# Will this change to a Trainium2 kernel pass its check?

The kernel runs 3 model parts in a row (vith, minicpm2, bitnet) on the 8 cores of one Trainium2 chip. It is written with Tile and Bass and kept as a source tree under src/, which a build step joins into one file. The check builds it, runs it in the instruction-level simulator with the race detector on, and compares the outputs with a reference. The source before the change passes.

## The change

~~~diff
--- a/src/bitnet/cache.py
+++ b/src/bitnet/cache.py
@@ -5,5 +5,6 @@
         ps = k.bank16(banks[i % len(banks)], 128, n * 128)
         for c in range(n):
             k.nc.tensor.transpose(ps[:, c * 128 : (c + 1) * 128], k.sb["b_kraw"][:, at + c, :], k.sb["ident"][:])
-        k.nc.any.tensor_copy(k.sb["b_kt"][:, at : at + n, :].rearrange("p c s -> p (c s)"), ps)
+        copy = k.nc.scalar.copy if i % 2 else k.nc.vector.tensor_copy
+        copy(k.sb["b_kt"][:, at : at + n, :].rearrange("p c s -> p (c s)"), ps)
 
--- a/src/main.py
+++ b/src/main.py
@@ -14,5 +14,6 @@
     arena = Arena(nc, consts.ENTRIES + vectors.ENTRIES + norm.ENTRIES + vith.ENTRIES + minicpm2.ENTRIES + bitnet.ENTRIES, STAGES)
     k = Kernel(tc, ins, outs, arena)
     k.dram = {"v_out": nc.dram_tensor("v_out", [512, 1280], BF16), "m_out": nc.dram_tensor("m_out", [512, 1536], BF16)}
-    run(k, Stream(k, vith.LOADS + minicpm2.LOADS + bitnet.LOADS))
+    with tc.manual_schedule():
+        run(k, Stream(k, vith.LOADS + minicpm2.LOADS + bitnet.LOADS))
 
--- a/src/vith/mlp.py
+++ b/src/vith/mlp.py
@@ -3,14 +3,23 @@
 from src.common.vectors import column
 from src.vith.config import HID_TILES, TILES
 def run(k):
-    nc, sb = k.nc, k.sb
+    nc, sb, tc = k.nc, k.sb, k.tc
     h = sb["v_hall"][:].rearrange("p r (t n) -> p r t n", n=OWN)
     b0 = column("vith_b_up").start
-    for m in range(HID_TILES):
-        ps = k.bank(m, 128, TOKENS)
-        for t in range(TILES):
-            nc.tensor.matmul(ps, lhsT=sb["v_wup"][:, t, m * 128 : (m + 1) * 128], rhs=h[:, :, t, :], start=t == 0, stop=t == TILES - 1)
-        nc.scalar.activation(sb["v_hid"][:, m, :], ps, FN.Gelu_apprx_tanh, bias=sb["vec"][:, b0 + m : b0 + m + 1])
+    full, empty = tc.alloc_semaphore("up_full"), tc.alloc_semaphore("up_empty")
+    done = {
+        (full, HID_TILES): [sb["v_wup"], sb["v_hall"]],
+        (empty, HID_TILES): [sb["v_hid"], sb["vec"], *k.banks[0:HID_TILES]],
+    }
+    done = {key: [t[:] for t in ts] for key, ts in done.items()}
+    with tc.tile_critical(name="v_up", done=done):
+        for m in range(HID_TILES):
+            ps = k.bank(m, 128, TOKENS)
+            for t in range(TILES):
+                mm = nc.tensor.matmul(ps, lhsT=sb["v_wup"][:, t, m * 128 : (m + 1) * 128], rhs=h[:, :, t, :], start=t == 0, stop=t == TILES - 1)
+            mm.then_inc(full, 1)
+            nc.scalar.wait_ge(full, m + 1)
+            nc.scalar.activation(sb["v_hid"][:, m, :], ps, FN.Gelu_apprx_tanh, bias=sb["vec"][:, b0 + m : b0 + m + 1]).then_inc(empty, 1)
     partial.project(
         k, sb["v_part"][:], TILES, lambda s, m: sb["v_wdown"][:, s, m * 128 : (m + 1) * 128], lambda s: sb["v_hid"][:, s, :], HID_TILES, (5, 6, 7, 0, 1, 2)
     )
~~~

## Review

The diff wraps the up-projection of src/vith/mlp.py in a tile_critical with two semaphores; the call of partial.project after it stays as it was. What does the source of src/main.py set up around run, and in which order do the loads come?

~~~text
$ cat -n src/main.py | sed -n '1,60p'
1	from src.bitnet import plan as bitnet
2	from src.common import consts, norm, vectors
3	from src.common.arena import Arena
4	from src.common.hw import BF16
5	from src.common.kernel import Kernel
6	from src.common.stream import Stream
7	from src.minicpm2 import plan as minicpm2
8	from src.schedule import STAGES, run
9	from src.vith import plan as vith
10	def input_shard_spec():
11	    return {**vith.SHARDS, **minicpm2.SHARDS, **bitnet.SHARDS}
12	def tile_stack_vith_minicpm2_bitnet_kernel(tc, ins, outs):
13	    nc = tc.nc
14	    arena = Arena(nc, consts.ENTRIES + vectors.ENTRIES + norm.ENTRIES + vith.ENTRIES + minicpm2.ENTRIES + bitnet.ENTRIES, STAGES)
15	    k = Kernel(tc, ins, outs, arena)
16	    k.dram = {"v_out": nc.dram_tensor("v_out", [512, 1280], BF16), "m_out": nc.dram_tensor("m_out", [512, 1536], BF16)}
17	    run(k, Stream(k, vith.LOADS + minicpm2.LOADS + bitnet.LOADS))
~~~

The lines of src/main.py import STAGES and run from src/schedule.py, and line 17 calls run with a Stream of loads; they do not show the order of the stages. In which order does src/schedule.py run the stages, and which of them follow the up-projection?

~~~text
$ cat -n src/schedule.py | sed -n '1,60p'
1	from src.bitnet import attention as b_attention, cache as b_cache, down as b_down, mlp as b_mlp, norms as b_norms, oproj as b_oproj, qkv as b_qkv, tables as b_tables
2	from src.common import consts, vectors
3	from src.vith import attention as v_attention, embed, mlp as v_mlp, norms as v_norms, oproj as v_oproj, output as v_output, qkv as v_qkv
4	from src.minicpm2 import attention as m_attention, mlp as m_mlp, norms as m_norms, oproj as m_oproj, output as m_output, qkv as m_qkv, tables as m_tables
5	STAGES = ["start", "v_norm1", "v_qkv", "v_attn", "v_oproj", "v_norm2", "v_mlp", "v_end", "m_norm1", "m_qkv", "m_attn", "m_oproj", "m_norm2", "m_mlp", "m_end", "b_norm1", "b_qkv", "b_attn", "b_oproj", "b_norm2", "b_mlp", "b_down", "end"]
6	def run(k, stream):
7	    embed.load(k)
8	    embed.load_vectors(k)
9	    vectors.load(k, k.nc.scalar)
10	    consts.build(k)
11	    stream.issue("start")
12	    m_tables.load(k, k.nc.scalar)
13	    m_tables.build(k)
14	    b_tables.load(k, k.nc.scalar)
15	    b_tables.build(k)
16	    embed.turn(k, 0)
17	    vectors.turn(k, 3)
18	    v_norms.first(k)
19	    stream.issue("v_norm1")
20	    m_tables.turn(k, 4)
21	    v_qkv.run(k)
22	    v_attention.run(k)
23	    v_oproj.run(k)
24	    v_norms.second(k)
25	    stream.issue("v_norm2")
26	    v_mlp.run(k)
27	    v_output.finish(k)
28	    stream.issue("v_end")
29	    m_norms.first(k)
30	    stream.issue("m_norm1")
31	    b_cache.turn(k, 0, 32, (4, 5, 6, 7))
32	    v_output.store(k)
33	    m_qkv.run(k)
34	    m_attention.run(k)
35	    stream.issue("m_attn")
36	    m_oproj.run(k)
37	    b_cache.turn(k, 32, 60, (4, 5, 6, 7))
38	    m_norms.second(k)
39	    stream.issue("m_norm2")
40	    m_mlp.run(k)
41	    m_output.finish(k)
42	    stream.issue("m_end")
43	    b_norms.first(k)
44	    m_output.store(k)
45	    b_norms.slices(k)
46	    b_qkv.run(k)
47	    b_attention.run(k)
48	    b_oproj.run(k)
49	    b_norms.second(k)
50	    b_mlp.run(k)
51	    b_down.run(k)
~~~

In src/schedule.py line 24 calls v_norms.second, line 26 v_mlp.run, line 27 v_output.finish, and STAGES has v_norm2 before v_mlp. The diff puts all of run under tc.manual_schedule with one tile_critical inside. Where do the libraries define manual_schedule and tile_critical?

~~~text
$ grep -rnE 'manual_schedule|tile_critical|alloc_semaphore' lib/concourse
(library or docs, not printed)
~~~

In src/schedule.py line 26 calls v_mlp.run and line 27 v_output.finish; the diff's critical section lists its tiles in done. Which other places in src use HID_TILES, v_hid, v_hall, v_wup or k.banks, and how many tiles does HID_TILES stand for?

~~~text
$ grep -rnE 'HID_TILES|v_hid|v_hall|v_wup|banks|def bank|tile_critical|semaphore|OWN =|TOKENS =|TILES =' src
src/minicpm2/config.py:3:TILES = WIDTH // 128
src/minicpm2/config.py:8:HID_TILES = 4
src/minicpm2/mlp.py:3:from src.minicpm2.config import HID, HID_TILES, TILES
src/minicpm2/mlp.py:7:    for m in range(HID_TILES):
src/minicpm2/mlp.py:18:        k, sb["m_part"][:], TILES, lambda s, m: sb["m_wdown"][:, s, m * 128 : (m + 1) * 128], lambda s: sb["m_hid"][:, s, :], HID_TILES, (4, 5, 6, 7, 0, 1)
src/minicpm2/plan.py:3:from src.minicpm2.config import DIM, HEADS, HID, HID_TILES, TILES, WIDTH
src/minicpm2/plan.py:13:    ("m_wgate", (128, TILES, HID * HID_TILES), BF16, "v_norm2", "m_mlp"),
src/minicpm2/plan.py:14:    ("m_wup", (128, TILES, HID * HID_TILES), BF16, "v_end", "m_mlp"),
src/minicpm2/plan.py:15:    ("m_wdown", (HID, HID_TILES, WIDTH), BF16, "v_end", "m_mlp"),
src/minicpm2/plan.py:40:    ("m_hid", (HID, HID_TILES, TOKENS), BF16, "m_mlp", "m_mlp"),
src/common/partial.py:2:def project(k, part, tiles, lhs, rhs, steps, banks):
src/common/partial.py:6:        ps = k.bank(banks[m % len(banks)], 128, TOKENS)
src/common/arena.py:34:        self.banks = [nc.alloc_psum_tensor(f"bank{i}", [128, 512], F32) for i in range(8)]
src/common/rows.py:2:def turn(k, out, y, banks):
src/common/rows.py:4:    for b, lo in zip(banks, range(0, tiles, 8)):
src/common/exchange.py:19:def sum_slots(k, rs, banks, width):
src/common/exchange.py:21:    for b, lo in zip(banks, range(0, width, 512)):
src/common/residual.py:4:def add(k, x, rs, banks, scale=1.0, bias=None, out=None):
src/common/residual.py:9:    for ps, lo, n in exchange.sum_slots(k, rs, banks, tiles * OWN):
src/common/hw.py:9:TOKENS = 512
src/common/hw.py:10:OWN = TOKENS // CORES
src/common/kernel.py:6:        self.banks = arena.banks
src/common/kernel.py:7:    def bank(self, i, rows, cols, row0=0, col0=0):
src/common/kernel.py:8:        return self.banks[i][row0 : row0 + rows, col0 : col0 + cols]
src/common/kernel.py:9:    def bank16(self, i, rows, cols, row0=0, col0=0):
src/common/kernel.py:10:        view = self.banks[i][row0 : row0 + rows, :].bitcast(BF16)
src/vith/config.py:3:TILES = WIDTH // 128
src/vith/config.py:8:HID_TILES = HIDDEN // 128
src/vith/mlp.py:4:from src.vith.config import HID_TILES, TILES
src/vith/mlp.py:7:    h = sb["v_hall"][:].rearrange("p r (t n) -> p r t n", n=OWN)
src/vith/mlp.py:9:    for m in range(HID_TILES):
src/vith/mlp.py:12:            nc.tensor.matmul(ps, lhsT=sb["v_wup"][:, t, m * 128 : (m + 1) * 128], rhs=h[:, :, t, :], start=t == 0, stop=t == TILES - 1)
src/vith/mlp.py:13:        nc.scalar.activation(sb["v_hid"][:, m, :], ps, FN.Gelu_apprx_tanh, bias=sb["vec"][:, b0 + m : b0 + m + 1])
src/vith/mlp.py:15:        k, sb["v_part"][:], TILES, lambda s, m: sb["v_wdown"][:, s, m * 128 : (m + 1) * 128], lambda s: sb["v_hid"][:, s, :], HID_TILES, (5, 6, 7, 0, 1, 2)
src/vith/plan.py:3:from src.vith.config import DIM, HEADS, HIDDEN, HID_TILES, MINE, TILES, WIDTH
src/vith/plan.py:15:    ("v_wup", (128, TILES, HIDDEN), BF16, "start", "v_mlp"),
src/vith/plan.py:16:    ("v_wdown", (128, HID_TILES, WIDTH), BF16, "start", "v_mlp"),
src/vith/plan.py:23:    ("v_hall", (128, CORES, TILES * OWN), BF16, "v_norm1", "v_mlp"),
src/vith/plan.py:34:    ("v_hid", (128, HID_TILES, TOKENS), BF16, "v_mlp", "v_mlp"),
src/vith/plan.py:49:    Load("v_wup", _whole("v_wup"), _rows("vith_w_up"), "start"),
(57 lines in all)
~~~

The grep for v_hid and banks shows src/vith/mlp.py line 15 hands banks 5, 6, 7, 0, 1, 2 to partial.project; HID_TILES is HIDDEN // 128, without a value yet. The grep in lib pointed to manual_schedule at tile_rust.pyi 667 and tile_critical at 849. What does manual_schedule demand of a kernel?

~~~text
$ cat -n lib/concourse/tile_rust.pyi | sed -n '660,739p'
(library or docs, not printed)
~~~

tile_rust.pyi 667 gives the signature of manual_schedule, without its demands; line 734 says alloc_semaphore serves a kernel's own protocol. Which pages of docs say what a tile_critical with done waits for on entry, what later readers and writers wait for, and what order manual_schedule keeps?

~~~text
$ grep -rnE 'done=|done map|manual_schedule|nc\.any|critical section' docs
(library or docs, not printed)
~~~

The grep pointed to docs/trainium-docs/programming-models/02-tile.md, lines 118 to 207, on sections and manual schedules. It also showed that a manual region refuses nc.any where it orders an engine the operation could use. What does a section with done wait for on entry, what rules bind the listed tiles, and when does a manual region fail?

~~~text
$ cat -n docs/trainium-docs/programming-models/02-tile.md | sed -n '132,210p'
(library or docs, not printed)
~~~

02-tile.md 151 to 207 showed: with done, each body instruction waits for what came earlier on its own tensors, and later code that depends on how the body used a listed tile waits for the listed value; tensors that alloc_sbuf_tensor_at put on shared bytes under different names are ordered outside the body and at its edges; a manual region holds its engines to the written order and refuses nc.any if it orders an engine that the operation could take. Hazards: a leftover any, a lost wait on banks or bytes, a cyclic order. Where does src use any, pools, placements or engine waits?

~~~text
$ grep -rnE '\bany\b|getattr|tile_pool|pool\.|alloc_|add_manual_dep|issue_after|no_sync_barrier|no_dep|high_priority|wait_|then_inc|collective|strict_bb|TileQueue|engines?\b' src
src/minicpm2/tables.py:4:def load(k, engine):
src/minicpm2/tables.py:11:            engine.dma_start(k.sb["m_trig"][at : at + OWN_A, c, :, 0:32], head[r])
src/minicpm2/tables.py:12:            engine.dma_start(k.sb["m_trig"][at + OWN_A : at + OWN, c, :, 0:32], rest[r])
src/common/arena.py:32:        self.slab = nc.alloc_sbuf_tensor("arena", [128, (top - nc.sbuf_base) // 2], BF16)
src/common/arena.py:33:        self.sb = {e[0]: nc.alloc_sbuf_tensor_at(e[0], list(e[1]), e[2], offset=at[e[0]]) for e in entries}
src/common/arena.py:34:        self.banks = [nc.alloc_psum_tensor(f"bank{i}", [128, 512], F32) for i in range(8)]
src/common/vectors.py:17:def load(k, engine):
src/common/vectors.py:22:        engine.dma_start(rows[c.start : c.stop, 0:width], k.ins[name][:].rearrange("(r w) -> r w", w=width))
src/common/exchange.py:3:    with k.tc.collective(replica_groups=GROUP, shared_outs=[out], sems=1) as cc:
src/common/exchange.py:6:        cc.wait_inc(got, n, acquire=[out])
src/common/exchange.py:8:    with k.tc.collective(replica_groups=GROUP, shared_outs=[out], sems=1) as cc:
src/common/exchange.py:11:        cc.wait_inc(got, n, acquire=[out])
src/common/exchange.py:14:    with k.tc.collective(replica_groups=GROUP, shared_outs=[out], sems=1) as cc:
src/common/exchange.py:18:        cc.wait_inc(got, n, acquire=[out])
src/common/exchange.py:29:    with k.tc.collective(replica_groups=GROUP, shared_outs=[out], sems=1) as cc:
src/common/exchange.py:32:        cc.wait_inc(got, n, acquire=[out])
src/build.py:6:module's names by string (globals(), getattr on a module), assignments to another module's names.
src/build.py:51:            ours = ours or isinstance(n, ast.Import) and any(a.name.split(".")[0] == "src" for a in n.names)
src/build.py:52:            if ours and (n not in self.tree.body or getattr(n, "level", 0)):
src/build.py:84:        local = lambda name: any(name in s for s in scopes)
src/build.py:85:        at = f"{path_of(self.name)}:{getattr(n, 'lineno', 0)}"
src/build.py:116:            outer = [*a.defaults, *filter(None, a.kw_defaults), *getattr(n, "decorator_list", ())]
src/build.py:117:            outer += [x for x in (*(y.annotation for y in args), getattr(n, "returns", None)) if x]
src/build.py:177:        return any(x == b or (x not in seen and needs(x, b, seen)) for x in LOADED[a].strong - {a})
src/build.py:185:            if x not in begun and (x in m.strong or not any(needs(x, y, set()) for y in begun - set(order))):
src/bitnet/tables.py:3:def load(k, engine):
src/bitnet/tables.py:6:            engine.dma_start(k.sb["b_trig"][at : at + 64, c : c + 1], k.ins[name][:, :].rearrange("o e -> e o"))
src/bitnet/cache.py:8:        k.nc.any.tensor_copy(k.sb["b_kt"][:, at : at + n, :].rearrange("p c s -> p (c s)"), ps)
~~~

The grep over src found any on an engine in src/bitnet/cache.py line 8, which the diff replaces, no tile pools, and wait_inc in src/common/exchange.py lines 6, 11, 18 and 32. Placements stand in src/common/arena.py 32 to 34. Which engines and banks does the exchange use, and can a written order block across cores?

~~~text
$ cat -n src/common/exchange.py | sed -n '1,40p'
1	from src.common.hw import ALU, CORES, F32, GROUP
2	def gather(k, out, mine):
3	    with k.tc.collective(replica_groups=GROUP, shared_outs=[out], sems=1) as cc:
4	        (got,) = cc.sems
5	        n = cc.remote_dma_broadcast_einops(out, mine, remote_sem=got, repeat="R p f -> S p R f")
6	        cc.wait_inc(got, n, acquire=[out])
7	def swap(k, out, parts):
8	    with k.tc.collective(replica_groups=GROUP, shared_outs=[out], sems=1) as cc:
9	        (got,) = cc.sems
10	        n = cc.remote_dma_broadcast_einops(out, parts, remote_sem=got, rearrange="R p S f -> S p R f")
11	        cc.wait_inc(got, n, acquire=[out])
12	def rows_everywhere(k, out, mine, split):
13	    a = CORES * split
14	    with k.tc.collective(replica_groups=GROUP, shared_outs=[out], sems=1) as cc:
15	        (got,) = cc.sems
16	        n = cc.remote_dma_broadcast_einops(out[0:a, :], mine[0:split, :], remote_sem=got, repeat="R p f -> S (R p) f")
17	        n += cc.remote_dma_broadcast_einops(out[a:, :], mine[split:, :], remote_sem=got, repeat="R p f -> S (R p) f")
18	        cc.wait_inc(got, n, acquire=[out])
19	def sum_slots(k, rs, banks, width):
20	    out = []
21	    for b, lo in zip(banks, range(0, width, 512)):
22	        n = min(512, width - lo)
23	        ps = k.bank(b, 128, n)
24	        for r in range(CORES):
25	            k.nc.tensor.matmul(ps, lhsT=k.sb["ident"][:], rhs=rs[:, r, lo : lo + n], start=r == 0, stop=r == CORES - 1)
26	        out.append((ps, lo, n))
27	    return out
28	def _swap_rows(k, out, calls):
29	    with k.tc.collective(replica_groups=GROUP, shared_outs=[out], sems=1) as cc:
30	        (got,) = cc.sems
31	        n = sum(cc.remote_dma_broadcast_einops(dst, src, remote_sem=got, rearrange=p) for dst, src, p in calls)
32	        cc.wait_inc(got, n, acquire=[out])
33	def sequences_to_owner(k, mine, qkv, q_cols, kv_cols):
34	    q_end = CORES * q_cols
35	    q = mine[:, 0:q_end].rearrange("a (r f) -> a r f", r=CORES)
36	    kv = mine[:, q_end:].rearrange("a (c r f) -> a c r f", c=2, r=CORES)
37	    _swap_rows(k, mine, [
38	        (q, qkv[:, 0:q_cols], "R (S a) f -> S a R f"),
39	        (kv, qkv[:, q_cols:].rearrange("n (c f) -> n c f", c=2), "R (S a) c f -> S a c R f"),
40	    ])
~~~

In src/common/exchange.py sum_slots, lines 19 to 27, matmuls into the caller's banks on nc.tensor, and each collective is written with its wait_inc after its send, as in lines 3 to 6. Which tiles share bytes is decided where src/common/arena.py places them, seen in the last grep at lines 32 to 34. Under which names does src/common/arena.py place v_wup, v_hall and v_hid?

~~~text
$ cat -n src/common/arena.py | sed -n '1,40p'
1	from concourse import mybir
2	from src.common.hw import BF16, F32
3	ALIGN = 64
4	SPARE = 1024
5	def bytes_of(shape, dtype):
6	    n = mybir.dt.size(dtype)
7	    for d in shape[1:]:
8	        n *= d
9	    return -(-n // ALIGN) * ALIGN
10	def lay(entries, stages, base, limit):
11	    spans = []
12	    for order, (name, shape, dtype, first, last) in enumerate(entries):
13	        a, b = stages.index(first), stages.index(last)
14	        assert a <= b, name
15	        spans.append((name, bytes_of(shape, dtype), a, b, order))
16	    placed, out = [], {}
17	    for name, size, a, b, _ in sorted(spans, key=lambda s: (-(s[3] - s[2]) * s[1], s[4])):
18	        at = base
19	        for lo, hi in sorted((lo, hi) for lo, hi, c, d in placed if not (d < a or b < c)):
20	            if lo - at >= size:
21	                break
22	            at = max(at, hi)
23	        assert at + size <= limit, f"{name}: no room for {size} bytes"
24	        placed.append((at, at + size, a, b))
25	        out[name] = at
26	    return out, max(hi for _, hi, _, _ in placed)
27	class Arena:
28	    def __init__(self, nc, entries, stages):
29	        base = -(-nc.sbuf_base // ALIGN) * ALIGN
30	        at, top = lay(entries, stages, base, nc.sbuf_usable_end - SPARE)
31	        print(f"SBUF plan: {top - base} bytes from {base} of {nc.sbuf_usable_end}")
32	        self.slab = nc.alloc_sbuf_tensor("arena", [128, (top - nc.sbuf_base) // 2], BF16)
33	        self.sb = {e[0]: nc.alloc_sbuf_tensor_at(e[0], list(e[1]), e[2], offset=at[e[0]]) for e in entries}
34	        self.banks = [nc.alloc_psum_tensor(f"bank{i}", [128, 512], F32) for i in range(8)]
35	    def __getitem__(self, name):
36	        return self.sb[name]
~~~

src/common/arena.py line 33 places each tile under its own name over a slab named arena, line 32, so Tile treats sharers as aliases; the sharers of v_wup, v_hall and v_hid those lines did not show. Which banks do the neighbours of the section take, what is HIDDEN, does anything use the slab, and does scalar.copy occur?

~~~text
$ grep -rnE 'slab|HIDDEN =|residual\.add|scalar\.copy|banks\[|for m in|bank\(|bank16\(|exchange\.(swap|gather)|rows\.turn|for i, |\.project\(' src
src/minicpm2/output.py:6:    residual.add(k, sb["m_x"][:], sb["m_rs"][:], (0, 1), scale=DAMP, out=sb["m_y"][:])
src/minicpm2/output.py:9:    rows.turn(k, sb["m_ytok"][:], sb["m_y"][:], (2, 3))
src/minicpm2/tables.py:28:        ps = k.bank16(bank + c, 128, 512)
src/minicpm2/mlp.py:7:    for m in range(HID_TILES):
src/minicpm2/mlp.py:9:        for i, w in enumerate(("m_wgate", "m_wup")):
src/minicpm2/mlp.py:10:            ps = k.bank((2 * m + i) % 4, HID, TOKENS)
src/minicpm2/mlp.py:17:    partial.project(
src/minicpm2/mlp.py:20:    exchange.swap(k, sb["m_rs"][:], sb["m_part"][:])
src/minicpm2/attention.py:15:        for i, (at, n) in enumerate(zip(TILE_STARTS, TILE_SIZES)):
src/minicpm2/attention.py:17:            s = k.bank(u % 3, n, end)
src/minicpm2/attention.py:22:            t = k.bank16(3 + u % 3, 128, 5 * 104)
src/minicpm2/attention.py:29:                nc.scalar.copy(dst, src)
src/minicpm2/attention.py:34:        ps = k.bank(6 + j // 2, DIM, TOKENS, row0=row)
src/minicpm2/qkv.py:12:    nc.scalar.copy(raw, ps)
src/minicpm2/qkv.py:20:    for i, out in ((1, "m_kq"), (0, "m_q01")):
src/minicpm2/qkv.py:21:        ps = k.bank(i, 128, TOKENS)
src/minicpm2/qkv.py:23:        _rope(k, ps, k.bank(2 + i, 128, TOKENS), i, sb[out][:])
src/minicpm2/qkv.py:24:    ps = k.bank(4, DIM, TOKENS)
src/minicpm2/qkv.py:27:        nc.scalar.copy(prompt(sb["m_vt"][:], part), slots(ps, part))
src/minicpm2/qkv.py:28:    turned = k.bank16(5, 128, 5 * DIM)
src/minicpm2/qkv.py:33:    ps = k.bank(6, 128, TOKENS)
src/minicpm2/qkv.py:35:    nc.scalar.copy(sb["m_k2"][64:128, :], ps[64:128, :])
src/minicpm2/norms.py:7:    exchange.gather(k, sb["m_hall"][:], sb["m_h"][:].rearrange("p t n -> p (t n)"))
src/minicpm2/norms.py:12:    residual.add(k, sb["m_x"][:], sb["m_rs"][:], (0, 1), scale=DAMP)
src/minicpm2/norms.py:14:    exchange.gather(k, sb["m_hall"][:], sb["m_h"][:].rearrange("p t n -> p (t n)"))
src/minicpm2/oproj.py:6:    partial.project(k, sb["m_part"][:], TILES, lambda s, m: w[s][:, m * 128 : (m + 1) * 128], lambda s: mix[s][:], 2, range(8))
src/minicpm2/oproj.py:7:    exchange.swap(k, sb["m_rs"][:], sb["m_part"][:])
src/common/norm.py:14:    for i, t in enumerate(tiles):
src/common/norm.py:25:    mean, var = k.bank(bank, 128, n), k.bank(bank, 128, n, col0=256)
src/common/norm.py:29:        k.nc.scalar.copy(x16, x)
src/common/norm.py:42:    var = k.bank(bank, 128, n)
src/common/partial.py:5:    for m in range(tiles):
src/common/partial.py:6:        ps = k.bank(banks[m % len(banks)], 128, TOKENS)
src/common/partial.py:11:            nc.scalar.copy(out[:, :, m, :], src)
src/common/arena.py:32:        self.slab = nc.alloc_sbuf_tensor("arena", [128, (top - nc.sbuf_base) // 2], BF16)
src/common/rows.py:6:        ps = k.bank16(b, OWN, n * 128)
src/common/vectors.py:24:    ps = k.bank16(bank, 128, TOTAL)
src/common/exchange.py:23:        ps = k.bank(b, 128, n)
src/common/kernel.py:7:    def bank(self, i, rows, cols, row0=0, col0=0):
src/common/kernel.py:8:        return self.banks[i][row0 : row0 + rows, col0 : col0 + cols]
(94 lines in all)
~~~

The 40 lines shown held scalar.copy in src/common/partial.py line 11 and the slab at src/common/arena.py line 32, but nothing of src/vith, neither HIDDEN nor its banks. v_norms.second comes before the section, src/schedule.py line 24. Who writes v_hall, which banks do the vith stages before and after take, and what is HIDDEN?

~~~text
$ grep -rnE 'HIDDEN =|residual\.add|exchange\.|norm\.|rows\.turn|"v_(hall|hid|wup|rs|part|x|h)"|bank(16)?\(' src/vith
src/vith/config.py:7:HIDDEN = 640
src/vith/output.py:6:    residual.add(k, sb["v_x"][:], sb["v_rs"][:], (0, 1), bias=sb["vec"][:, column("vith_b_down")], out=sb["v_y"][:])
src/vith/output.py:9:    rows.turn(k, sb["v_ytok"][:], sb["v_y"][:], (2, 3))
src/vith/output.py:10:    exchange.rows_everywhere(k, k.dram["v_out"][:, :], sb["v_ytok"][:], OWN_A)
src/vith/mlp.py:7:    h = sb["v_hall"][:].rearrange("p r (t n) -> p r t n", n=OWN)
src/vith/mlp.py:10:        ps = k.bank(m, 128, TOKENS)
src/vith/mlp.py:12:            nc.tensor.matmul(ps, lhsT=sb["v_wup"][:, t, m * 128 : (m + 1) * 128], rhs=h[:, :, t, :], start=t == 0, stop=t == TILES - 1)
src/vith/mlp.py:13:        nc.scalar.activation(sb["v_hid"][:, m, :], ps, FN.Gelu_apprx_tanh, bias=sb["vec"][:, b0 + m : b0 + m + 1])
src/vith/mlp.py:15:        k, sb["v_part"][:], TILES, lambda s, m: sb["v_wdown"][:, s, m * 128 : (m + 1) * 128], lambda s: sb["v_hid"][:, s, :], HID_TILES, (5, 6, 7, 0, 1, 2)
src/vith/mlp.py:17:    exchange.swap(k, sb["v_rs"][:], sb["v_part"][:])
src/vith/plan.py:15:    ("v_wup", (128, TILES, HIDDEN), BF16, "start", "v_mlp"),
src/vith/plan.py:21:    ("v_x", (128, TILES, OWN), F32, "v_norm1", "v_end"),
src/vith/plan.py:22:    ("v_h", (128, TILES, OWN), BF16, "v_norm1", "v_norm2"),
src/vith/plan.py:23:    ("v_hall", (128, CORES, TILES * OWN), BF16, "v_norm1", "v_mlp"),
src/vith/plan.py:32:    ("v_part", (128, CORES, TILES * OWN), BF16, "v_oproj", "v_end"),
src/vith/plan.py:33:    ("v_rs", (128, CORES, TILES * OWN), BF16, "v_oproj", "v_end"),
src/vith/plan.py:34:    ("v_hid", (128, HID_TILES, TOKENS), BF16, "v_mlp", "v_mlp"),
src/vith/plan.py:49:    Load("v_wup", _whole("v_wup"), _rows("vith_w_up"), "start"),
src/vith/attention.py:10:            s = k.bank(u % 3, 128, TOKENS)
src/vith/attention.py:14:            t = k.bank16(3 + u % 3, 128, TOKENS)
src/vith/attention.py:23:        ps = k.bank(6 + j, DIM, TOKENS)
src/vith/embed.py:16:    ps = k.bank16(bank, 128, TILES * OWN)
src/vith/embed.py:20:    ps = k.bank16(bank + 1, 128, TILES * OWN)
src/vith/embed.py:23:    k.nc.scalar.copy(k.sb["v_x"][:].rearrange("p t n -> p (t n)"), ps)
src/vith/qkv.py:6:    h = sb["v_hall"][:].rearrange("p r (t n) -> p r t n", n=OWN)
src/vith/qkv.py:10:            ps = k.bank(2 * i + j, DIM, TOKENS)
src/vith/qkv.py:18:    ps = k.bank16(6, 128, 8 * DIM)
src/vith/norms.py:6:    norm.layer_norm(k, sb["v_h"][:], sb["v_xperm"][:], sb["v_ga"][:], sb["v_ba"][:], 2)
src/vith/norms.py:7:    exchange.gather(k, sb["v_hall"][:], sb["v_h"][:].rearrange("p t n -> p (t n)"))
src/vith/norms.py:10:    residual.add(k, sb["v_x"][:], sb["v_rs"][:], (0, 1), bias=vec[:, column("vith_b_o")])
src/vith/norms.py:11:    norm.layer_norm(k, sb["v_h"][:], sb["v_x"][:], vec[:, column("vith_g_m")], vec[:, column("vith_b_m")], 2)
src/vith/norms.py:12:    exchange.gather(k, sb["v_hall"][:], sb["v_h"][:].rearrange("p t n -> p (t n)"))
src/vith/oproj.py:5:    partial.project(k, sb["v_part"][:], TILES, lambda s, m: sb["v_wo"][:, s, m * 128 : (m + 1) * 128], lambda s: sb["v_mix"][:, s, :], HEADS, range(8))
src/vith/oproj.py:6:    exchange.swap(k, sb["v_rs"][:], sb["v_part"][:])
~~~

The last grep gave HIDDEN = 640, v_hall gathered at src/vith/norms.py lines 7 and 12, and banks 0 and 1 passed to residual.add at line 10. It did not show the copies in src/common/partial.py or the byte offsets of the arena. Does the changed kernel build, run free of races and match the reference?

## Verdict

1. The change puts all of run under a written order on each engine, names the engines of the cache copies, and makes the up-projection a section with two semaphores. Before, Tile ordered each matmul and activation there.
2. Refusal of any: the grep found it in src/bitnet/cache.py line 8, and the diff replaces it. Closed.
3. Counts: HIDDEN 640 / 128 = 5. Each m adds 1 to full and 1 to empty, so both reach 5, the listed value; of wait_ and then_inc the grep of src showed only four wait_inc on the collectives' own semaphores. Closed.
4. Inside: scalar waits full >= m + 1 before reading bank m; banks 0 to 4 are distinct. The matmuls write in order on tensor. Closed.
5. Entry: v_hall comes from the gather at src/vith/norms.py line 12, and residual.add at line 10 was given banks 0 and 1. By 02-tile.md line 153 the body waits for earlier work on its tensors. Closed by that rule.
6. Exit: project reads v_hid and reuses banks 0, 1, 2; these wait for empty 5. Later tenants of v_wup and v_hall wait for full 5; line 154 covers the aliases of src/common/arena.py line 33. Offsets were not read, so which tiles share bytes is open, but the rule does not depend on it.
7. The risk that weighs most is a blocking order across cores: each collective is written with its send before its wait_inc, in the same order on every core, so likely no cycle. The lowering of ready signals was not read; weighed open, low.

Forecast: passes.

## The check

~~~text
tile_stack_vith_minicpm2_bitnet.py: 44 modules, 1079 lines
Relative error of output 0 in the simulator: 3.358e-03
Relative error of output 1 in the simulator: 3.801e-03
Relative error of output 2 in the simulator: 6.466e-03
1 passed
~~~

## What the pass rests on

The verdict run passed with relative errors 3.358e-03, 3.801e-03 and 6.466e-03, so the forecast held, though a pass does not show why. 02-tile.md line 118 says Tile adds no waits between instructions of a body. Does the check fail when scalar no longer waits for full before reading each bank?

In src/vith/mlp.py, inside the section v_up, nc.scalar.wait_ge(full, m + 1) holds each activation until the last matmul of bank m has incremented full. The activation reads on scalar the bank that tensor has written, and Tile adds no waits between instructions of a body. Without the wait nothing orders the read of bank m behind the matmuls: later code still waits for full and empty, but that does not reach inside the body. The race detector should report the PSUM bank.

~~~diff
--- a/src/vith/mlp.py
+++ b/src/vith/mlp.py
@@ -18,7 +18,6 @@
             for t in range(TILES):
                 mm = nc.tensor.matmul(ps, lhsT=sb["v_wup"][:, t, m * 128 : (m + 1) * 128], rhs=h[:, :, t, :], start=t == 0, stop=t == TILES - 1)
             mm.then_inc(full, 1)
-            nc.scalar.wait_ge(full, m + 1)
             nc.scalar.activation(sb["v_hid"][:, m, :], ps, FN.Gelu_apprx_tanh, bias=sb["vec"][:, b0 + m : b0 + m + 1]).then_inc(empty, 1)
     partial.project(
         k, sb["v_part"][:], TILES, lambda s, m: sb["v_wdown"][:, s, m * 128 : (m + 1) * 128], lambda s: sb["v_hid"][:, s, :], HID_TILES, (5, 6, 7, 0, 1, 2)
~~~

The build should succeed; the simulator should then stop with RaceCondition on a PSUM bank among banks 0 to 4, likely between a tensor matmul write and the scalar activation read in src/vith/mlp.py.

~~~text
tile_stack_vith_minicpm2_bitnet.py: 44 modules, 1078 lines
E   concourse.bass_interp.WorkerRaceCondition: Worker process crashed during simulation: 1 (exit code 1), 2 (exit code 1), 3 (exit code 1), 4 (exit code 1), 5 (exit code 1), 6 (exit code 1), 7 (exit code 1), 8 (exit code 1)
E   Worker 1 raised bass_rust.PsumBankConflict: PSUM bank conflict (core 0): PE WRITE(bank0) and the earlier Activation READ(bank0) both use PSUM bank 0, partitions 0-31, and nothing orders them: the earlier instruction is Activation instruction #56 and engine PE is only synchronized with Activation instructions through #55. Two engines may not access one 2048-byte PSUM bank within the same 32-partition quadrant at the same time, reads included and whether or not their bytes overlap (here partitions 0-127 on Activation and 0-127 on PE): the bank is one single-ported RAM per partition and the hardware does not arbitrate. On trn2 the NEFF runs to completion and NRT reports TRAINIUM_NC_ERROR_TYPE_PSUM_COLLISION (NRT_EXEC_COMPLETED_WITH_ERR, code 1004), a colliding read can return corrupted data and a colliding Activation or DVE write is mostly dropped; measured for every pairing of a PE write, an Activation read or write and a DVE read or write in one block, clean across quadrants and across banks. Order the two with a semaphore wait, or put them on different banks. (neuron-cc's schedul
E   Prior Instruction I-629 : ACT Activation out=[dt.bfloat16@timed_kernel/v_hid_129_set:[[2560, 128], [1, 512]]] in=[dt.float32@bank0_set:[[512, 128], [1, 512]], dt.float32@timed_kernel/vec_102_set+36:[[115, 128], [1, 1]], 1, 0] func=ActivationFunctionType.Gelu_apprx_tanh  update:S[up_empty]++1 layer=timed_kernel
E   Current Instruction I-619 :  PE Matmult wait:S[DMAHOSTGEN0_88]>=32 out=[dt.float32@bank0_set:[[512, 128], [1, 512]]] in=[dt.bfloat16@timed_kernel/v_hall_118_set:[[5120, 128], [640, 8], [1, 64]], dt.bfloat16@timed_kernel/v_wup_110_set:[[6400, 128], [1, 128]]] start_tensor_calc=True stop_tensor_calc=False tile_size=(128, 128) tile_position=(0, 0)  layer=timed_kernel
E   Prior READ AP: PhysicalAccessPattern(ap=[[512, 128], [1, 512]], offset=0, dtype=dt.float32, dynamic_ap_info=None, memref='bank0', memsetref='bank0_set', shape_register=None, bass_ap=None)
E   Current WRITE AP: PhysicalAccessPattern(ap=[[512, 128], [1, 512]], offset=0, dtype=dt.float32, dynamic_ap_info=None, memref='bank0', memsetref='bank0_set', shape_register=None, bass_ap=None)
E   Prior Instruction Traceback:
E     File "test_sim_stack_vith_minicpm2_bitnet.py", line 1161, in test_tile_stack_vith_minicpm2_bitnet
E       _rtest()
E     File "test_sim_stack_vith_minicpm2_bitnet.py", line 867, in test_tile_stack_vith_minicpm2_bitnet
E       _ret = tile_stack_vith_minicpm2_bitnet_kernel(tc, ins, outs)
E     File "src/main.py:18, in tile_stack_vith_minicpm2_bitnet_kernel
E       schedule__run(k, common_stream__Stream(k, vith_plan__LOADS + minicpm2_plan__LOADS + bitnet_plan__LOADS))
E     File "src/schedule.py:26, in schedule__run
E       vith_mlp__run(k)
E     File "src/vith/mlp.py:21, in vith_mlp__run
E       nc.scalar.activation(sb["v_hid"][:, m, :], ps, common_hw__FN.Gelu_apprx_tanh, bias=sb["vec"][:, b0 + m : b0 + m + 1]).then_inc(empty, 1)
E   Current Instruction Traceback:
E     File "test_sim_stack_vith_minicpm2_bitnet.py", line 1161, in test_tile_stack_vith_minicpm2_bitnet
E       _rtest()
E     File "test_sim_stack_vith_minicpm2_bitnet.py", line 867, in test_tile_stack_vith_minicpm2_bitnet
E       _ret = tile_stack_vith_minicpm2_bitnet_kernel(tc, ins, outs)
E     File "src/main.py:18, in tile_stack_vith_minicpm2_bitnet_kernel
E       schedule__run(k, common_stream__Stream(k, vith_plan__LOADS + minicpm2_plan__LOADS + bitnet_plan__LOADS))
E     File "src/schedule.py:26, in schedule__run
E       vith_mlp__run(k)
E     File "src/vith/mlp.py:19, in vith_mlp__run
E       mm = nc.tensor.matmul(ps, lhsT=sb["v_wup"][:, t, m * 128 : (m + 1) * 128], rhs=h[:, :, t, :], start=t == 0, stop=t == vith_config__TILES - 1)
E   (The other workers' errors are in this exception's `raised`, and on stderr.)
1 failed
~~~

## Why

In src/vith/mlp.py, inside section v_up, scalar waits for full to reach m + 1 before the activation reads bank m, and the last matmul into that bank increments full. By 02-tile.md, line 118, Tile itself puts no waits between the instructions of such a body. With that one wait deleted, the kernel failed: worker 1 raised PsumBankConflict, since the activation had read bank0 first and the PE write that followed was not ordered with it. That run bears out this wait; the runs do not isolate the done lists, the written order of the engines or the copies in src/bitnet/cache.py.

In these runs, the kernel passed where each activation of the up-projection read its bank behind the matmuls into it, and failed where nothing ordered the read and the write of bank0.

Read before the verdict: src/main.py:1-60, src/schedule.py:1-60, lib/concourse/tile_rust.pyi:660-739, docs/trainium-docs/programming-models/02-tile.md:132-210, src/common/exchange.py:1-40, src/common/arena.py:1-40.
